# Will this change to a Trainium2 kernel pass its check?

The kernel runs 3 model parts in a row (electra, cnx2, lstm) on the 8 cores of one Trainium2 chip. It is written with Tile and Bass and kept as a source tree under src/, which a build step joins into one file. The check builds it, runs it in the instruction-level simulator with the race detector on, and compares the outputs with a reference. The source before the change passes.

## The change

~~~diff
--- a/src/common/views.py
+++ b/src/common/views.py
@@ -8,4 +8,7 @@
 def repeat(ap, count):
     dims = [list(d) for d in ap.ap]
     return bass.AP(ap.tensor, ap.offset, [dims[0], [0, count], *dims[1:]])
+def edges(ap, halo):
+    part, k, n = (list(d) for d in ap.ap)
+    return bass.AP(ap.tensor, ap.offset, [part, k, [n[0] * (n[1] - halo), 2], [n[0], halo]])
 
--- a/src/electra/layer.py
+++ b/src/electra/layer.py
@@ -1,4 +1,5 @@
 from src.cnx2 import prepare as cnx2
+from src.common.pe import spin
 from src.electra import attend, ffn, leave, loads, qkv, rows
 from src.lstm import prepare as lstm
 def run(env, s, small, behind_mix, by_pool):
@@ -18,4 +19,5 @@
     leave.turn(env, s, marks)
     cnx2.cols(env, s, 1, (2, 0))
     lstm.initial(env, s, (2, 1))
+    spin(env, s, (3, 1), 1)
 
--- a/src/electra/leave.py
+++ b/src/electra/leave.py
@@ -1,9 +1,11 @@
 from concourse import mybir
 from concourse.alu_op_type import AluOpType as Op
 from src.common.exchange import Mail
-from src.common.pe import spin, transpose
-from src.electra.config import A_ROWS, B_ROWS, HALO, KEEP, WIN
+from src.common.pe import transpose
+from src.common.views import edges, repeat, spread
+from src.electra.config import A_ROWS, B_ROWS, D, HALO, KEEP, WIN
 Act = mybir.ActivationFunctionType
+QUARTER = D // 4
 def turn(env, s, marks):
     nc, a, ident, col, pe, act, dve, xb = env.nc, env.arena, env.arena["ident"], env.arena["col_a"], s.pe, s.act, s.dve, env.arena["c_xb"]
     for k in range(4):
@@ -11,7 +13,6 @@
         ps = s.take(bank)[:, 0:WIN]
         dve.hold(nc.tensor, marks[k])
         m = pe(transpose(env, ps, a["e_nx"][0:WIN, 128 * k:128 * k + 128], ident[0:WIN, 0:WIN]))
-        spin(env, s, (3, 1), 0 if k < 3 else 3)
         if k % 2:
             pe.hold(nc.scalar, m)
             s.give(bank, act, act(nc.scalar.activation(xb[:, k, :], ps, Act.Identity, bias=col[:, 12 + k:13 + k], scale=col[:, 8 + k:9 + k])))
@@ -21,9 +22,8 @@
     act.hold(nc.vector, act.n)
     dve.hold(nc.vector, dve.n)
     s.need(nc.vector, "edge")
-    for i, edge in enumerate((slice(0, HALO), slice(WIN - HALO, WIN))):
-        dve(nc.vector.tensor_scalar(out=xb[:, 0:4, edge], in0=xb[:, 0:4, edge], scalar1=a["edge"][:, i:i + 1], scalar2=None, op0=Op.mult))
-    s.note("c_xb", (dve, dve.n))
+    rim, mask = edges(xb[:, 0:4, :], HALO), repeat(spread(a["edge"][:], HALO), 4)
+    s.note("c_xb", (dve, dve(nc.vector.tensor_tensor(out=rim, in0=rim, in1=mask, op=Op.mult))))
     s.done(pe, pe.n, "e_nx")
     s.done(act, act.n, "col_a")
     s.done(dve, dve.n, "col_a")
@@ -32,14 +32,13 @@
         self.env, self.mail, self.i = env, Mail(env, "e_y0"), 0
     def quarter(self, s):
         i, self.i = self.i, self.i + 1
-        a, cols = self.env.arena, slice(128 * i, 128 * i + 128)
+        a, cols = self.env.arena, slice(QUARTER * i, QUARTER * i + QUARTER)
         s.need(self.env.nc.gpsimd, "e_y0")
-        self.mail.send(self.env, a["e_y0all"][:, :, cols], a["e_y0"][:, cols], "repeat", "R p f -> S p R f", shared=True)
-        if i == 3:
-            self.mail.close(s, ["e_y0all"], ["e_y0"])
-def store(env):
-    nc, a, y = env.nc, env.arena, env.outs[0]
-    al = a["e_y0all"]
+        m = self.mail.send(self.env, a[f"e_y0all{i}"][:], a["e_y0"][:, cols], "repeat", "R p f -> S p R f", shared=True)
+        s.done(self.mail.arrived, m, f"e_y0all{i}")
+        s.done(self.mail.sent, self.mail.sent.n, "e_y0")
+def store(env, i):
+    nc, al, y = env.nc, env.arena[f"e_y0all{i}"], env.outs[0][:, QUARTER * i:QUARTER * i + QUARTER]
     nc.sync.dma_start(out=y[256:640, :].rearrange("(r p) d -> p r d", p=B_ROWS), in_=al[HALO:HALO + B_ROWS, :, :])
     nc.sync.dma_start(out=y[0:256, :].rearrange("(r p) d -> p r d", p=A_ROWS), in_=al[WIN:KEEP, :, :])
 
--- a/src/electra/plan.py
+++ b/src/electra/plan.py
@@ -23,5 +23,5 @@
 ]
 ROWS = [("e_rows", (1, 6, D), BF16)]
 KEPT = [("e_y0", (KEEP, D), BF16)]
-SHARED = [("e_y0all", (KEEP, HEADS, D), BF16)]
+SHARED = [(f"e_y0all{i}", (KEEP, HEADS, D // 4), BF16) for i in range(4)]
 
--- a/src/lstm/layer.py
+++ b/src/lstm/layer.py
@@ -10,7 +10,7 @@
 from src.lstm.recur import Recurrence
 Act = mybir.ActivationFunctionType
 FILL = {
-    0: "spin 3", 1: "rows 0, columns, spin 4", 2: "rows 1, rows 2, bias, gain 0 6, spin 1", 3: "sums 0 6, gain 6 12, spin 3", 4: "0.project, spin 2, 0.flip",
+    0: "spin 3", 1: "rows 0, columns, spin 4", 2: "rows 1, bias, gain 0 6, spin 2", 3: "sums 0 6, gain 6 12, rows 2, spin 1", 4: "0.project, spin 2, 0.flip",
     5: "sums 6 12, spin 2", 6: "0.up 0 6, spin 2", 7: "0.up 6 12, spin 2", 8: "0.turn, 1.project, spin 1, 1.flip", 9: "0.down 0 1", 10: "0.down 2, 1.up 0 5",
     11: "1.up 5 12",
 }
@@ -18,7 +18,7 @@
 TAIL = """2.keep 11, 2.project, spin 1, 2.flip, 2.share_x 0, 2.share_x 1, 1.turn, 0.total, sqrt, 1.down 0 1 2, after x1_2, 1.share_parts, 0.share_out,
     2.up 0 6, 2.up 6 12, 2.finish, 2.share_parts, 1.total, after precv2, 1.share_out, spin 9, 2.total, 2.share_out"""
 RESIDUAL = {2: 0, 5: 1, 7: 2}
-STORES = {5: "e_y0all", 10: "l_y1r"}
+STORES = {**{4 + i: f"e_y0all{i}" for i in range(4)}, **{8 + t: f"l_y1r{t}" for t in range(3)}}
 class Stages:
     def __init__(self, env, s, posts, y0):
         self.env, self.s, self.posts, self.share = env, s, posts, y0
@@ -39,7 +39,7 @@
     def gain(self, a, b):
         prepare.mlp_gain(self.env, self.s, range(a, b))
     def sums(self, a, b):
-        prepare.mlp_sums(self.env, self.s, range(a, b), (2, 1))
+        prepare.mlp_sums(self.env, self.s, range(a, b), (3, 0))
     def sqrt(self):
         tables.warm(self.env, self.s, Act.Sqrt)
     def y0(self):
--- a/src/lstm/plan.py
+++ b/src/lstm/plan.py
@@ -21,6 +21,6 @@
     ("l_psend", (128, 2, H), BF16), ("l_precv", (128, 3, 8, UNITS), BF16),
     ("l_own", (128, 2, UNITS), BF16), ("l_diag", (128, 128), BF16),
 ]
-STORED = [("l_y1r", (128, 3, 768), BF16)]
+STORED = [(f"l_y1r{t}", (128, 768), BF16) for t in range(3)]
 SHARED = [(f"l_out{g}", (128, 8, UNITS), BF16) for g in range(3)]
 
--- a/src/lstm/post.py
+++ b/src/lstm/post.py
@@ -22,7 +22,7 @@
     def residual(self):
         a, g, r, row = self.a, self.g, self.r, BATCH * self.steps[0]
         rows = slice(row % 128, row % 128 + r)
-        src = a["l_y1r"][rows, row // 128, bass.ds(self.env.pid["pool"] % 4 * UNITS, UNITS)]
+        src = a[f"l_y1r{row // 128}"][rows, bass.ds(self.env.pid["pool"] % 4 * UNITS, UNITS)]
         self.s.need(self.nc.gpsimd, f"l_y1r{row // 128}")
         self.before("xo_made", self.nc.gpsimd, 2)
         if rows.start:
--- a/src/lstm/rows.py
+++ b/src/lstm/rows.py
@@ -22,11 +22,11 @@
         for k in range(3):
             mm = transpose(env, ps[:, 128 * k:128 * k + 128], a["y1t"][:, 3 * h + k, 128 * t:128 * t + 128], a["ident"][:])
         s.pe.hold(nc.scalar, s.pe(mm))
-        c = s.act(nc.scalar.activation(a["l_y1r"][:, t, 384 * h:384 * h + 384], ps[:, 0:384], Act.Copy))
+        c = s.act(nc.scalar.activation(a[f"l_y1r{t}"][:, 384 * h:384 * h + 384], ps[:, 0:384], Act.Copy))
         s.give((2, h), s.act, c)
     s.note(f"l_y1r{t}", (s.act, c))
     s.done(s.pe, s.pe.n, "y1t", "ident")
-    s.done(s.act, c, "l_y1r")
-def store(env):
-    env.nc.sync.dma_start(out=env.outs[1].rearrange("(t p) c -> p t c", p=128), in_=env.arena["l_y1r"][:])
+    s.done(s.act, c, f"l_y1r{t}")
+def store(env, t):
+    env.nc.sync.dma_start(out=env.outs[1][128 * t:128 * t + 128, :].rearrange("p (n c) -> p n c", c=256), in_=env.arena[f"l_y1r{t}"][:].rearrange("p (n c) -> p n c", c=256))
 
--- a/src/schedule.py
+++ b/src/schedule.py
@@ -34,12 +34,14 @@
                     lambda i: ((lloads.state(env), cloads.small(env, 1)), ())[i])
         pauses = [w0[1:] + thin("sp", 14, 22), w1[0:1] + w_in[1:3], w1[1:] + w_in[3:5] + thin("sp", 30, 32), w_in[5:6] + thin("sp", 22, 30), w_in[6:8] + up[0:3], []]
         cnx2.run(env, s, pauses, {p: lambda banks, g=g: lprepare.join(env, s, g, banks) for g, p in enumerate((2, 3, 4, 5))})
-        posts = lstm.run(env, s, [up[3:5], lloads.mlp_small(env) + up[5:6], up[6:8], wo[0:4], wo[4:8], md[0:1], [], md[1:3], md[3:5], md[5:6]])
+        posts = lstm.run(env, s, [up[3:5], lloads.mlp_small(env) + up[5:6], up[6:8], wo[0:4], wo[4:8], *([m] for m in md)])
         banks = [b[:] for b in env.arena.banks]
         for line in (s.pe, s.act, s.dve):
             s.done(line, line.n, *banks)
-    leave.store(env)
-    lrows.store(env)
+    for i in range(4):
+        leave.store(env, i)
+    for t in range(3):
+        lrows.store(env, t)
     for p in posts:
         p.store()
 
~~~

## Review

The change splits e_y0all and l_y1r into several tiles, moves spins and rows 2, changes the bank of sums and regroups the last loads. How does layer.py sequence its steps, and what does it do at the end of each store?

~~~text
$ cat -n src/lstm/layer.py | sed -n '1,80p'
1	from concourse import mybir
2	from src.common import tables
3	from src.common.exchange import Mail
4	from src.common.pe import linger, spin
5	from src.electra import leave
6	from src.lstm import prepare, rows
7	from src.lstm.config import STEPS, TILES
8	from src.lstm.last import Last
9	from src.lstm.post import Post
10	from src.lstm.recur import Recurrence
11	Act = mybir.ActivationFunctionType
12	FILL = {
13	    0: "spin 3", 1: "rows 0, columns, spin 4", 2: "rows 1, rows 2, bias, gain 0 6, spin 1", 3: "sums 0 6, gain 6 12, spin 3", 4: "0.project, spin 2, 0.flip",
14	    5: "sums 6 12, spin 2", 6: "0.up 0 6, spin 2", 7: "0.up 6 12, spin 2", 8: "0.turn, 1.project, spin 1, 1.flip", 9: "0.down 0 1", 10: "0.down 2, 1.up 0 5",
15	    11: "1.up 5 12",
16	}
17	LEE = {1: "y0", 2: "y0", 3: "y0", 4: "y0", 5: "0.share_x 0", 6: "0.share_x 1", 9: "1.share_x 0", 10: "1.share_x 1", 11: "0.share_parts"}
18	TAIL = """2.keep 11, 2.project, spin 1, 2.flip, 2.share_x 0, 2.share_x 1, 1.turn, 0.total, sqrt, 1.down 0 1 2, after x1_2, 1.share_parts, 0.share_out,
19	    2.up 0 6, 2.up 6 12, 2.finish, 2.share_parts, 1.total, after precv2, 1.share_out, spin 9, 2.total, 2.share_out"""
20	RESIDUAL = {2: 0, 5: 1, 7: 2}
21	STORES = {5: "e_y0all", 10: "l_y1r"}
22	class Stages:
23	    def __init__(self, env, s, posts, y0):
24	        self.env, self.s, self.posts, self.share = env, s, posts, y0
25	    def __call__(self, names):
26	        for name, *args in (n.split() for n in names.split(",") if n.strip()):
27	            tile, _, what = name.rpartition(".")
28	            getattr(self.posts[int(tile)] if tile else self, what)(*(int(x) if x.isdigit() else x for x in args))
29	    def after(self, name):
30	        self.s.need(self.env.nc.gpsimd, name)
31	    def spin(self, n):
32	        spin(self.env, self.s, (1, 0), n)
33	    def rows(self, t):
34	        rows.turn(self.env, self.s, t)
35	    def columns(self):
36	        prepare.mlp_columns(self.env, self.s)
37	    def bias(self):
38	        prepare.mlp_bias(self.env, self.s)
39	    def gain(self, a, b):
40	        prepare.mlp_gain(self.env, self.s, range(a, b))
41	    def sums(self, a, b):
42	        prepare.mlp_sums(self.env, self.s, range(a, b), (2, 1))
43	    def sqrt(self):
44	        tables.warm(self.env, self.s, Act.Sqrt)
45	    def y0(self):
46	        self.share.quarter(self.s)
47	def run(env, s, loads):
48	    mails = {n: Mail(env, f"l_{n}") for n in ("x00", "x01", "x10", "x11", "p0", "p1", "p2", "o0", "o1", "o2")}
49	    posts = [(Last if g == 2 else Post)(env, s, g, steps, [mails[f"x{g % 2}{h}"] for h in range(2)], mails[f"p{g}"], mails[f"o{g}"]) for g, steps in enumerate(TILES)]
50	    rec, y0 = Recurrence(env, s), leave.Share(env)
51	    stages, stores = Stages(env, s, posts, y0), []
52	    env.stream.issue(s, loads[0], gate=s.board["y1_sent"][0])
53	    tables.warm(env, s, Act.Sigmoid)
54	    rows.gather(env, s, 0, 1)
55	    for i in range(STEPS):
56	        step(env, s, rec, posts, i, stages)
57	        env.stream.issue(s, loads[i + 1] if i + 1 < len(loads) else [], gate=(s.dve, rec.copied))
58	        if i in STORES:
59	            stores.append(rec.mails[i % 2].sent)
60	            s.done(stores[-1], stores[-1].n, STORES[i])
61	    rec.close()
62	    rec.mails[(STEPS - 1) % 2].arrived.hold(env.nc.vector, rec.arrived[STEPS])
63	    stages(TAIL)
64	    for p, line in zip(posts, (posts[-1].p_mail.sent, posts[-1].o_mail.sent)):
65	        stores.append(line)
66	        s.done(line, line.n, f"l_out{p.g}")
67	    s.settle(env.nc.scalar, *(p.o_mail.arrived for p in posts), y0.mail.arrived, *stores)
68	    return posts
69	def step(env, s, rec, posts, i, stages):
70	    nc = env.nc
71	    if i == 0:
72	        env.stream.hold(nc.tensor, "l_bin", "l_wback")
73	        s.need(nc.tensor, "l_start", "l_win")
74	        rec.bias(0)
75	        rec.gates_h(0, stop=False)
76	        spin(env, s, (1, 0), 6)
77	        linger(env, s, (1, 0), s.board["y1_sent"][0], 2)
78	        for h in range(2):
79	            s.need(nc.tensor, f"y1t{h}")
80	            mm = rec.gates_x(0, range(3 * h, 3 * h + 3), stop=h == 1)
~~~

The change shows Mail used by leave.py. Which files are in src, so that the synchronisation classes can be opened?

~~~text
$ wc -l src/*
     1 src/NAME
   206 src/build.py
    10 src/cnx2/config.py
    70 src/cnx2/conv.py
    72 src/cnx2/ffn.py
    46 src/cnx2/finish.py
    55 src/cnx2/layer.py
    10 src/cnx2/loads.py
    17 src/cnx2/plan.py
    26 src/cnx2/prepare.py
    43 src/cnx2/response.py
    29 src/common/arena.py
    23 src/common/columns.py
    31 src/common/constants.py
    17 src/common/env.py
    28 src/common/exchange.py
    15 src/common/fold.py
    61 src/common/lines.py
    19 src/common/map.py
    23 src/common/norm.py
    10 src/common/pe.py
    43 src/common/stream.py
     6 src/common/tables.py
    10 src/common/views.py
     7 src/common/waits.py
    97 src/electra/attend.py
     8 src/electra/config.py
    73 src/electra/ffn.py
    20 src/electra/layer.py
    44 src/electra/leave.py
    30 src/electra/loads.py
    26 src/electra/plan.py
    62 src/electra/qkv.py
    70 src/electra/rows.py
    10 src/lstm/config.py
    78 src/lstm/last.py
   102 src/lstm/layer.py
    31 src/lstm/loads.py
    25 src/lstm/plan.py
   205 src/lstm/post.py
    89 src/lstm/prepare.py
    76 src/lstm/recur.py
    31 src/lstm/rows.py
    13 src/main.py
    44 src/schedule.py
  2012 total
~~~

layer.py lines 57 to 60 tie a store to rec.mails[i % 2].sent. What do hold, need, note, done, take and give do in lines.py?

~~~text
$ cat -n src/common/lines.py | sed -n '1,61p'
1	from contextlib import contextmanager
2	from src.common.waits import Waits
3	class Line:
4	    def __init__(self, tc, name, step=1, fresh=False):
5	        self.sem, self.step, self.n, self.name = tc.alloc_semaphore(name, fresh=fresh), step, 0, name
6	        self.wait = Waits(self.sem)
7	    def __call__(self, inst):
8	        inst.then_inc(self.sem, self.step)
9	        self.n += self.step
10	        return self.n
11	    def hold(self, engine, mark):
12	        self.wait(engine, mark)
13	class Section:
14	    def __init__(self, env, done):
15	        self.env, self.done_at, self.board, self.credit, self.settled = env, done, {}, {}, set()
16	        self.pe, self.act, self.dve, self.pool = env.lines
17	    def done(self, line, mark, *names):
18	        whole = [self.env.arena[n][:] if isinstance(n, str) else self.env.arena.pair_of(n) for n in names]
19	        self.done_at.setdefault((line.sem, mark), []).extend(whole)
20	    def settle(self, engine, *keep):
21	        last, kept = {}, {line.sem.num for line in (*self.env.lines, *keep)}
22	        for line in self.env.transfers:
23	            if line.n and line.sem.num not in kept:
24	                last[line.sem.num] = (line.sem, line.n)
25	                self.settled.add(line.sem.num)
26	        for sem, mark in self.env.stream.ends():
27	            last[sem.num] = (sem, mark)
28	        for sem, mark in last.values():
29	            engine.wait_ge(sem, mark)
30	        dropped = [self.done_at.pop(key) for key in list(self.done_at) if key[0].num in last]
31	        listed = {t.tensor.name for tensors in self.done_at.values() for t in tensors}
32	        bare = {t.tensor.name: t for tensors in dropped for t in tensors if t.tensor.name not in listed}
33	        self.done_at.setdefault((self.pe.sem, self.pe.n), []).extend(bare.values())
34	    def close_lines(self):
35	        for line in (*self.env.lines, *self.env.transfers):
36	            if line.n and line.sem.num not in self.settled:
37	                self.done_at.setdefault((line.sem, line.n), [])
38	    def note(self, name, *marks):
39	        self.board[name] = marks
40	    def need(self, engine, *names):
41	        for name in names:
42	            for line, mark in self.board[name]:
43	                line.hold(engine, mark)
44	    def meet(self, *engines):
45	        for engine in engines:
46	            for line in self.env.lines:
47	                line.hold(engine, line.n)
48	    def give(self, bank, line, mark):
49	        self.credit[bank] = (line, mark)
50	    def take(self, bank):
51	        if bank in self.credit:
52	            line, mark = self.credit.pop(bank)
53	            line.hold(self.env.nc.tensor, mark)
54	        return self.env.arena.banks[bank[0]][:, bank[1], :]
55	@contextmanager
56	def section(env, name):
57	    done = {}
58	    with env.tc.tile_critical(name=name, done=done):
59	        sec = Section(env, done)
60	        yield sec
61	        sec.close_lines()
~~~

lines.py lines 17 to 19 and 48 to 53 showed done as a release map keyed by semaphore and mark, and take as the only wait a bank gets from its credit in those lines. What do Mail.send and Mail.close do, and what does send return?

~~~text
$ cat -n src/common/exchange.py | sed -n '1,28p'
1	from src.common.lines import Line
2	ARRIVED = 16
3	class Mail:
4	    def __init__(self, env, name, renew=False):
5	        self.name, self.renew, self.outs = name, renew, []
6	        self.arrived = Line(env.tc, f"{name}_in", ARRIVED, fresh=True)
7	        env.transfers.append(self.arrived)
8	        self.own(env)
9	    def own(self, env):
10	        self.sent = Line(env.tc, f"{self.name}_out{len(self.outs) or ''}", env.nc.gpsimd.remote_dma_broadcast_local_sem_inc)
11	        self.outs.append(self.sent)
12	        env.transfers.append(self.sent)
13	    def send(self, env, dst, src, kind, pattern, shared=False, **sizes):
14	        if self.renew and self.sent.n:
15	            self.own(env)
16	        env.nc.gpsimd.remote_dma_broadcast_einops(dst, src, self.arrived.sem, self.sent.sem, sizes=sizes or None, **{kind: pattern})
17	        self.arrived.n += ARRIVED * (2 if shared else 1)
18	        self.sent.n += self.sent.step
19	        return self.arrived.n
20	    def close(self, s, dst, src):
21	        s.done(self.arrived, self.arrived.n, *dst)
22	        for sent in self.outs:
23	            s.done(sent, sent.n, *src)
24	def hello(env, s):
25	    a, mail = env.arena, Mail(env, "hello")
26	    s.need(env.nc.gpsimd, "half")
27	    mail.send(env, a["hello"][:].rearrange("p (r f) -> p r f", f=1), a["half"][0:1, 0:1], "repeat", "R p f -> S p R f")
28	    mail.close(s, ["hello"], ["half"])
~~~

exchange.py lines 16 to 19 show the arrived count raised 32 per shared send, and send returns that count. In recur.py, how do the recurrence mails order the cores?

~~~text
$ cat -n src/lstm/recur.py | sed -n '1,76p'
1	from concourse import mybir
2	from concourse.alu_op_type import AluOpType as Op
3	from src.common.arena import BF16
4	from src.common.exchange import Mail
5	from src.lstm.config import BATCH, CT, SLOTS, STEPS, V, XK, weight_slot
6	Act = mybir.ActivationFunctionType
7	G = 4 * V
8	class Recurrence:
9	    def __init__(self, env, s):
10	        self.env, self.s, self.mails = env, s, [Mail(env, f"l_h{i}", renew=True) for i in range(2)]
11	        self.arrived = {}
12	    def bank(self, i):
13	        return self.env.arena.banks[0][:, i % 2, 0:G]
14	    def gates(self, i, lhs, w, slots, start=False, stop=False):
15	        ps = self.bank(i)
16	        for c in slots:
17	            for j in range(CT):
18	                mm = self.env.nc.tensor.matmul(ps[BATCH * j:BATCH * j + BATCH, :].rearrange("p (g v) -> p g v", g=4), lhsT=lhs(c),
19	                                               rhs=w(c)[:, :, V * j:V * j + V], start=start and c == 0, stop=stop and c == slots[-1])
20	        return mm
21	    def bias(self, i):
22	        a = self.env.arena
23	        self.s.take((0, i % 2))
24	        return self.gates(i, lambda c: a["ones"][0:1, 0:BATCH], lambda c: a["l_bin"][:], [0], start=True)
25	    def gates_x(self, i, slots=range(XK), stop=False):
26	        a = self.env.arena
27	        return self.gates(i, lambda c: a["y1t"][:, c, BATCH * i:BATCH * i + BATCH], lambda c: a["l_win"][:, c, :, :], slots, stop=stop)
28	    def gates_h(self, i, stop=True):
29	        a, nc = self.env.arena, self.env.nc
30	        if i in self.arrived:
31	            self.mails[(i - 1) % 2].arrived.hold(nc.tensor, self.arrived[i])
32	        mm = self.gates(i, lambda c: a["l_hT"][:, i, BATCH * c:BATCH * c + BATCH], lambda c: a["l_wback"][:, weight_slot(c), :, :], range(SLOTS), stop=stop)
33	        self.ready = self.s.pe(mm) if stop else None
34	    def cell(self, i):
35	        s, nc, a = self.s, self.env.nc, self.env.arena
36	        ps, gc, m2 = self.bank(i), a["l_gc"], a["l_m"]
37	        iff = a["l_if"][:, i % 2, :]
38	        s.pe.hold(nc.scalar, self.ready)
39	        s.act(nc.scalar.activation(gc[:, 0:V], ps[:, 2 * V:3 * V], Act.Tanh))
40	        m = s.act(nc.scalar.activation(iff, ps[:, 0:2 * V], Act.Sigmoid))
41	        s.act.hold(nc.vector, m)
42	        self.terms = s.dve(nc.vector.tensor_tensor(out=a["l_t"][:], in0=iff, in1=gc[:], op=Op.mult))
43	        self.out_gate = s.act(nc.scalar.activation(a["l_o"][:], ps[:, 3 * V:4 * V], Act.Sigmoid))
44	        s.give((0, i % 2), s.act, self.out_gate)
45	        mail = self.mails[i % 2]
46	        mail.sent.hold(nc.vector, mail.sent.n)
47	        if i + 1 < STEPS:
48	            s.dve.hold(nc.vector, s.dve(nc.vector.tensor_tensor(out=m2[:], in0=iff, in1=gc[:], op=Op.mult)))
49	            s.dve(nc.vector.tensor_tensor(out=gc[:, V:2 * V], in0=m2[:, 0:V], in1=m2[:, V:2 * V], op=Op.add))
50	    def share(self, i):
51	        env, s, nc, a = self.env, self.s, self.env.nc, self.env.arena
52	        oT, cT = s.take((1, 1)).bitcast(BF16)[0:V, 0:128], s.take((1, 0))[0:V, 0:128]
53	        hs, mail, ident = a["l_hs"][:, i % 2, :], self.mails[i % 2], a["ident"]
54	        s.dve.hold(nc.tensor, self.terms)
55	        nc.tensor.matmul(cT, lhsT=a["l_t"][:, 0:V], rhs=ident[:], start=True, stop=False)
56	        m = s.pe(nc.tensor.matmul(cT, lhsT=a["l_t"][:, V:2 * V], rhs=ident[:], start=False, stop=True))
57	        s.act.hold(nc.tensor, self.out_gate)
58	        self.turned = s.pe(nc.tensor.transpose(oT, a["l_o"][:], ident[:]))
59	        s.pe.hold(nc.scalar, m)
60	        t = s.act(nc.scalar.activation(a["l_tc"][:], cT, Act.Tanh))
61	        s.give((1, 0), s.act, t)
62	        s.pe.hold(nc.vector, self.turned)
63	        s.act.hold(nc.vector, t)
64	        m = s.dve(nc.vector.tensor_tensor(out=hs, in0=oT, in1=a["l_tc"][:], op=Op.mult))
65	        s.give((1, 1), s.dve, m)
66	        s.dve.hold(nc.gpsimd, m)
67	        self.copied = m
68	        dst = a["l_hT"][:, i + 1, :].rearrange("p (k f) -> p k f", k=3)
69	        self.arrived[i + 1] = mail.send(env, dst, hs, "repeat", "R (k q) f -> S (q R) k f", k=3, q=16)
70	    def close(self):
71	        s = self.s
72	        s.done(s.pe, s.pe.n, "l_hT", "l_wback", "l_win", "y1t", "l_bin", "ones", "l_t", "l_o")
73	        s.done(s.act, s.act.n, "l_if", "l_o", "l_gc", "l_tc")
74	        s.done(s.dve, s.dve.n, "l_if", "l_o", "l_gc", "l_m", "l_tc", "l_t", "l_hs")
75	        for mail in self.mails:
76	            mail.close(s, ["l_hT"], ["l_hs"])
~~~

recur.py line 10 makes the h mails with renew=True, so by exchange.py lines 14 and 15 each send after a mail's first gets a new sent semaphore. The earlier read of layer.py stopped at line 80, inside step. How does the rest of step place the LEE and FILL entries around the recurrence?

~~~text
$ cat -n src/lstm/layer.py | sed -n '69,102p'
69	def step(env, s, rec, posts, i, stages):
70	    nc = env.nc
71	    if i == 0:
72	        env.stream.hold(nc.tensor, "l_bin", "l_wback")
73	        s.need(nc.tensor, "l_start", "l_win")
74	        rec.bias(0)
75	        rec.gates_h(0, stop=False)
76	        spin(env, s, (1, 0), 6)
77	        linger(env, s, (1, 0), s.board["y1_sent"][0], 2)
78	        for h in range(2):
79	            s.need(nc.tensor, f"y1t{h}")
80	            mm = rec.gates_x(0, range(3 * h, 3 * h + 3), stop=h == 1)
81	        rec.ready = s.pe(mm)
82	        rec.cell(0)
83	        rec.share(0)
84	        rows.gather(env, s, 1, 8)
85	        s.need(nc.tensor, "y1t0", "y1t1")
86	    else:
87	        rec.gates_h(i)
88	        for e in (nc.vector, nc.gpsimd):
89	            rec.mails[(i - 1) % 2].arrived.hold(e, rec.arrived[i])
90	        next(p for p in posts if i - 1 in p.steps).keep(i - 1)
91	        stages(LEE.get(i, ""))
92	        rec.cell(i)
93	    if i + 1 < STEPS:
94	        rec.bias(i + 1)
95	        rec.gates_x(i + 1)
96	    if i:
97	        rec.share(i)
98	    stages(FILL[i])
99	    if i + 1 < STEPS:
100	        linger(env, s, (1, 0), (rec.mails[i % 2].sent, rec.mails[i % 2].sent.n), 1)
101	    if i in RESIDUAL:
102	        posts[RESIDUAL[i]].residual()
~~~

Quarter sends share one arrived count. Which pages of docs explain the done map and a wait on a semaphore that a later broadcast raises too?

~~~text
$ grep -rnE 'done=|done map|early|sent twice|another sender|semaphore race|SemaphoreRace|intermediate|out of order|remote_sem' docs
(library or docs, not printed)
~~~

The docs grep pointed to 02-tile.md lines 118 to 160 for critical sections and to 05-dma-engines.md line 152, which warns that two transfers in flight on one semaphore can pass a wait before the first has landed. What are the rules of the done map?

~~~text
$ cat -n docs/trainium-docs/programming-models/02-tile.md | sed -n '116,164p'
(library or docs, not printed)
~~~

How does that page treat a wait on a partial count when several transfers share a semaphore?

~~~text
$ cat -n docs/trainium-docs/engines/05-dma-engines.md | sed -n '146,160p'
(library or docs, not printed)
~~~

05-dma-engines.md line 152 says a partial wait on a semaphore shared by transfers in flight can pass early; by 02-tile.md line 147 a tile listed under several keys counts as finished once all of them are reached. In post.py, which waits does residual put before reading l_y1r?

~~~text
$ cat -n src/lstm/post.py | sed -n '1,75p'
1	from concourse import bass, mybir
2	from concourse.alu_op_type import AluOpType as Op
3	from src.common import norm
4	from src.common.pe import transpose
5	from src.lstm.config import BATCH, EPS, MID, SLOTS, UNITS, weight_slot
6	Act = mybir.ActivationFunctionType
7	HALF = UNITS // 2
8	RINGS = {"project": (3, 1), "flip": (2, 0), "up": (3, 0), "turn": (2, 1), "down": ((3, 0), (2, 0), (2, 1)), "total": (3, 1)}
9	class Post:
10	    banks, root = RINGS, "pool"
11	    def __init__(self, env, s, g, steps, x_mails, p_mail, o_mail):
12	        self.env, self.s, self.g, self.a, self.nc, self.steps = env, s, g, env.arena, env.nc, steps
13	        self.r, self.ring = BATCH * len(steps), g % 2
14	        self.x_mails, self.p_mail, self.o_mail = x_mails, p_mail, o_mail
15	    def note(self, key, *marks):
16	        self.s.note(f"{key}{self.g}", *marks)
17	    def need(self, engine, *keys):
18	        self.s.need(engine, *(f"{key}{self.g}" for key in keys))
19	    def before(self, key, engine, n=1):
20	        if self.g >= n:
21	            self.s.need(engine, f"{key}{self.g - n}")
22	    def residual(self):
23	        a, g, r, row = self.a, self.g, self.r, BATCH * self.steps[0]
24	        rows = slice(row % 128, row % 128 + r)
25	        src = a["l_y1r"][rows, row // 128, bass.ds(self.env.pid["pool"] % 4 * UNITS, UNITS)]
26	        self.s.need(self.nc.gpsimd, f"l_y1r{row // 128}")
27	        self.before("xo_made", self.nc.gpsimd, 2)
28	        if rows.start:
29	            self.s.pool.hold(self.nc.gpsimd, self.s.pool.n)
30	        self.note("xres", (self.s.pool, self.s.pool(self.nc.gpsimd.tensor_copy(out=a["l_xres"][0:r, self.ring, :], in_=src))))
31	        if rows.start:
32	            self.s.pool.hold(self.nc.gpsimd, self.s.pool.n)
33	        self.s.done(self.s.pool, self.s.pool.n, "l_xres")
34	    def bias(self, ps, name, cols=slice(0, UNITS)):
35	        a = self.a
36	        self.env.stream.hold(self.nc.tensor, name)
37	        self.nc.tensor.matmul(ps, lhsT=a["ones"][0:1, 0:ps.shape[0]], rhs=a[name][:, cols], start=True, stop=False)
38	    def keep(self, step):
39	        a, s, k = self.a, self.s, BATCH * self.steps.index(step)
40	        if k == 0:
41	            self.before("kept_read", self.nc.vector)
42	        m = s.dve(self.nc.vector.tensor_copy(out=a["l_tr"][:, :, k:k + BATCH], in_=a["l_hT"][:, step + 1, :].rearrange("p (c b) -> p c b", b=BATCH)))
43	        self.note("kept", (s.dve, m))
44	        s.done(s.dve, m, "l_tr", "l_hT")
45	    def project(self):
46	        a, nc, s, g, r = self.a, self.nc, self.s, self.g, self.r
47	        bank, xo = self.banks["project"], a["l_xo"][0:r, g, :]
48	        ps = s.take(bank)[0:r, 0:UNITS]
49	        self.env.stream.hold(nc.tensor, "l_wo")
50	        self.bias(ps, "l_bo")
51	        self.need(nc.tensor, "kept")
52	        for c in range(SLOTS):
53	            mm = nc.tensor.matmul(ps, lhsT=a["l_tr"][:, c, 0:r], rhs=a["l_wo"][:, weight_slot(c), :], start=False, stop=c == SLOTS - 1)
54	        m = s.pe(mm)
55	        self.note("kept_read", (s.pe, m))
56	        s.pe.hold(nc.vector, m)
57	        self.need(nc.vector, "xres")
58	        self.before("flipped", nc.vector, 2)
59	        self.before("x_sent", nc.vector, 2)
60	        x = [s.dve(nc.vector.tensor_tensor(out=out, in0=ps, in1=a["l_xres"][0:r, self.ring, :], op=Op.add)) for out in (a["l_xs"][0:r, self.ring, :], xo)]
61	        s.give(bank, s.dve, x[1])
62	        self.note("xs", (s.dve, x[0]))
63	        self.note("xo_made", (s.dve, x[1]))
64	        s.dve.hold(nc.vector, x[1])
65	        st = s.dve(nc.vector.bn_stats(out=a["l_st"][0:r, self.ring, :], in_=xo))
66	        self.note("st", (s.dve, st))
67	        s.done(s.pe, m, "l_hT", "l_tr", "l_wo", "l_bo", "ones")
68	        s.done(s.dve, st, "l_xres", "l_xo", "l_st", "l_xs")
69	    def flip(self):
70	        a, nc, s, r = self.a, self.nc, self.s, self.r
71	        ps, xs = s.take(self.banks["flip"]), a["l_xs"][0:r, self.ring, :]
72	        self.need(nc.tensor, "xs")
73	        for h in range(2):
74	            mm = transpose(self.env, ps[0:HALF, r * h:r * h + r], xs[:, HALF * h:HALF * h + HALF], a["ident"][0:r, 0:r])
75	        m = s.pe(mm)
~~~

The bank of mlp_sums changes from (2, 1) to (3, 0) and rows 2 moves behind the gains. In prepare.py, what does mlp_sums do with its bank?

~~~text
$ cat -n src/lstm/prepare.py | sed -n '30,89p'
30	def join(env, s, g, banks):
31	    nc, a, w = env.nc, env.arena, env.arena["l_win"]
32	    env.stream.hold(nc.tensor, "l_win", first=2 * g + 2)
33	    for c, bank in enumerate(banks):
34	        ps = s.take(bank)[:, PAD:PAD + 2 * UNITS].rearrange("p (k u) -> p k u", k=2)
35	        for h in range(2):
36	            mm = nc.tensor.matmul(ps, lhsT=a["ident"][:], rhs=w[:, XK * h + 2 * c:XK * h + 2 * c + 2, g, :], start=h == 0, stop=h == 1)
37	        m, out = s.pe(mm), w[:, 2 * c:2 * c + 2, g, :]
38	        if c == 1:
39	            s.pe.hold(nc.scalar, m)
40	            s.give(bank, s.act, s.act(nc.scalar.activation(out, ps, Act.Copy)))
41	        else:
42	            s.pe.hold(nc.vector, m)
43	            s.give(bank, s.dve, s.dve(nc.vector.tensor_copy(out=out, in_=ps)))
44	    s.note("l_win", (s.dve, s.dve.n), (s.act, s.act.n))
45	    s.done(s.dve, s.dve.n, "l_win")
46	    s.done(s.act, s.act.n, "l_win")
47	def mlp_columns(env, s):
48	    nc, a = env.nc, env.arena
49	    env.stream.hold(nc.vector, "l_stage")
50	    out, src = a["l_staged"], a["l_stage"]
51	    s.dve(nc.vector.tensor_copy(out=out[:], in_=src[:]))
52	    s.dve.hold(nc.vector, s.dve.n)
53	    m = s.dve(nc.vector.tensor_copy(out=out[0:2 * SLOTS, :].rearrange("n (q r) -> n q r", r=8), in_=src[0:2 * SLOTS, :].rearrange("n (r q) -> n q r", r=8)))
54	    s.dve.hold(nc.tensor, m)
55	    s.done(s.dve, m, "l_stage")
56	    columns.turn(env, s, "l_staged", 27, (3, 1), "l_col", "l_colb")
57	def mlp_bias(env, s):
58	    nc, a, col, colb = env.nc, env.arena, env.arena["l_col"], env.arena["l_colb"]
59	    env.stream.hold(nc.tensor, "l_wmup")
60	    s.need(nc.tensor, "l_colb")
61	    m = fold.bias(env, s, a["l_wmup"], SLOTS, 3, colb[:, 12:24], col[:, 24:27], a["l_bmup"][:], (3, 1))
62	    s.note("l_bmup", (s.dve, m), (s.pe, s.pe.n))
63	    s.done(s.pe, s.pe.n, "l_colb")
64	def mlp_gain(env, s, ks):
65	    nc, a = env.nc, env.arena
66	    for e in (nc.scalar, nc.vector):
67	        s.need(e, "l_bmup", "l_colb")
68	    for k in ks:
69	        w, col = a["l_wmup"][:, k, :], a["l_col"][:, k:k + 1]
70	        if k % 2:
71	            m = s.act(nc.scalar.activation(w, w, Act.Copy, scale=col))
72	        else:
73	            m2 = s.dve(nc.vector.tensor_scalar_mul(w, w, col))
74	    s.note("l_wmup", (s.act, m), (s.dve, m2))
75	    s.done(s.act, m, "l_wmup", "l_col")
76	    s.done(s.dve, m2, "l_wmup", "l_col")
77	def mlp_sums(env, s, ks, bank):
78	    nc, a = env.nc, env.arena
79	    ps = (s.take(bank) if ks[0] == 0 else a.banks[bank[0]][:, bank[1], :])[:, 0:MID]
80	    s.need(nc.tensor, "l_wmup")
81	    for k in ks:
82	        mm = nc.tensor.matmul(ps, lhsT=a["ones"][:], rhs=a["l_wmup"][:, k, :], start=k == 0, stop=k == SLOTS - 1)
83	    if ks[-1] == SLOTS - 1:
84	        s.pe.hold(nc.vector, s.pe(mm))
85	        m = s.dve(nc.vector.tensor_scalar(out=a["l_sums"][:], in0=ps, scalar1=-1.0, scalar2=None, op0=Op.mult))
86	        s.give(bank, s.dve, m)
87	        s.note("l_sums", (s.dve, m))
88	        s.done(s.pe, s.pe.n, "ones", "l_wmup")
89	        s.done(s.dve, m, "l_sums")
~~~

prepare.py lines 77 to 89 keep the sums bank open from step 3 to step 5, and rows 2 takes (2, 0) and (2, 1) by rows.py, so the move to (3, 0) matters; residual needs the noted y1r tile. The open hazard is the count of leave.py's one arrived semaphore. Which result does the check give?

## Verdict

1. The change splits e_y0all and l_y1r, stores each part separately, moves rows 2, and moves the sums bank from (2, 1) to (3, 0).
2. Banks: sums are open from step 3 to step 5. RINGS gives (3, 0) to up from step 6, and prepare.py line 86 gives the bank back before. Closed for these users.
3. Each residual needs the note of its l_y1r tile (post.py line 26). Rows 2, now at step 3, still comes before the residuals of steps 5 and 7. Closed.
4. Before, e_y0all was released at the final count of e_y0_in, 4 sends of 32 (exchange.py line 17), so every increment was needed.
5. Now quarter i is released at 32(i + 1) on that same semaphore. Each core sends the next quarter one step later (LEE); the recurrence mails that gate it prove h arrivals, on other semaphores, and no line read waits for a quarter's arrival before the next is sent.
6. A quick core's quarter 1 can meet the wait at 32 while another core's quarter 0 is in flight; 05-dma-engines.md line 152 names this. The second key, the local h sent count, does not count the arrivals of the quarters. This weighs most: likely reported as a semaphore race.

Forecast: semaphore race.

## The check

~~~text
tile_stack_electra_cnx2_lstm.py: 43 modules, 1856 lines
E   concourse.bass_interp.WorkerRaceCondition: Worker process crashed during simulation: 1 (exit code 1), 2 (exit code 1), 3 (exit code 1), 4 (exit code 1), 5 (exit code 1), 6 (exit code 1), 7 (exit code 1), 8 (exit code 1)
E   Worker 1 raised bass_rust.SemaphoreRace: SP (I-3951) waits for semaphore $171 e_y0_in >= 32, which can be met by core 0 (I-1988) (incremented it to 4), core 2 (I-1988) (incremented it to 8), core 1 (I-1988) (incremented it to 12), core 6 (I-1988) (incremented it to 16), core 7 (I-1988) (incremented it to 20), core 5 (I-1988) (incremented it to 24), core 4 (I-1988) (incremented it to 28), core 3 (I-1988) (incremented it to 32) and also by core 5 (I-2477) (incremented it to 100), core 1 (I-2477) (incremented it to 104), core 7 (I-2477) (incremented it to 108), core 6 (I-2477) (incremented it to 112), core 4 (I-2477) (incremented it to 116), core 3 (I-2477) (incremented it to 120), core 0 (I-2477) (incremented it to 124), core 2 (I-2477) (incremented it to 128): on hardware the wait may pass after either.
E   (The other workers' errors are in this exception's `raised`, and on stderr.)
1 failed
~~~

## Finding the cause

The check named SP's wait for e_y0_in at 32, met by increments of I-1988 to 32 and of I-2477 from 100 to 128. A semaphore per quarter needs more ids. Which ids and semaphore names does check.log print, and does it name another wait?

~~~text
$ grep -rnE 'raised|semaphores? |fresh' check.log
29:bass_rust.SemaphoreRace: SP (I-3951) waits for semaphore $171 e_y0_in >= 32, which can be met by core 1 (I-1988) (incremented it to 4), core 2 (I-1988) (incremented it to 8), core 6 (I-1988) (incremented it to 12), core 0 (I-1988) (incremented it to 16), core 7 (I-1988) (incremented it to 20), core 5 (I-1988) (incre
43:bass_rust.SemaphoreRace: SP (I-3951) waits for semaphore $171 e_y0_in >= 32, which can be met by core 2 (I-1988) (incremented it to 4), core 1 (I-1988) (incremented it to 8), core 6 (I-1988) (incremented it to 12), core 0 (I-1988) (incremented it to 16), core 7 (I-1988) (incremented it to 20), core 5 (I-1988) (incre
57:bass_rust.SemaphoreRace: SP (I-3951) waits for semaphore $171 e_y0_in >= 32, which can be met by core 6 (I-1988) (incremented it to 4), core 2 (I-1988) (incremented it to 8), core 1 (I-1988) (incremented it to 12), core 0 (I-1988) (incremented it to 16), core 7 (I-1988) (incremented it to 20), core 5 (I-1988) (incre
71:bass_rust.SemaphoreRace: SP (I-3951) waits for semaphore $171 e_y0_in >= 32, which can be met by core 2 (I-1988) (incremented it to 4), core 1 (I-1988) (incremented it to 8), core 6 (I-1988) (incremented it to 12), core 0 (I-1988) (incremented it to 16), core 7 (I-1988) (incremented it to 20), core 5 (I-1988) (incre
85:bass_rust.SemaphoreRace: SP (I-3951) waits for semaphore $171 e_y0_in >= 32, which can be met by core 2 (I-1988) (incremented it to 4), core 1 (I-1988) (incremented it to 8), core 6 (I-1988) (incremented it to 12), core 0 (I-1988) (incremented it to 16), core 7 (I-1988) (incremented it to 20), core 5 (I-1988) (incre
99:bass_rust.SemaphoreRace: SP (I-3951) waits for semaphore $171 e_y0_in >= 32, which can be met by core 2 (I-1988) (incremented it to 4), core 1 (I-1988) (incremented it to 8), core 6 (I-1988) (incremented it to 12), core 0 (I-1988) (incremented it to 16), core 5 (I-1988) (incremented it to 20), core 7 (I-1988) (incre
113:bass_rust.SemaphoreRace: SP (I-3951) waits for semaphore $171 e_y0_in >= 32, which can be met by core 2 (I-1988) (incremented it to 4), core 1 (I-1988) (incremented it to 8), core 6 (I-1988) (incremented it to 12), core 0 (I-1988) (incremented it to 16), core 7 (I-1988) (incremented it to 20), core 5 (I-1988) (incr
127:bass_rust.SemaphoreRace: SP (I-3951) waits for semaphore $171 e_y0_in >= 32, which can be met by core 0 (I-1988) (incremented it to 4), core 2 (I-1988) (incremented it to 8), core 1 (I-1988) (incremented it to 12), core 6 (I-1988) (incremented it to 16), core 7 (I-1988) (incremented it to 20), core 5 (I-1988) (incr
142:E   Worker 1 raised bass_rust.SemaphoreRace: SP (I-3951) waits for semaphore $171 e_y0_in >= 32, which can be met by core 0 (I-1988) (incremented it to 4), core 2 (I-1988) (incremented it to 8), core 1 (I-1988) (incremented it to 12), core 6 (I-1988) (incremented it to 16), core 7 (I-1988) (incremented it to 20), c
143:E   (The other workers' errors are in this exception's `raised`, and on stderr.)
~~~

Which lines of src allocate or free semaphores, and which use the mail of the quarters or the y0 share?

~~~text
$ grep -rnE 'alloc_semaphore|free_semaphores|Line\(|y0\.mail|self\.mail\b|y0\b|leave\.Share' src
src/electra/plan.py:25:KEPT = [("e_y0", (KEEP, D), BF16)]
src/electra/leave.py:32:        self.env, self.mail, self.i = env, Mail(env, "e_y0"), 0
src/electra/leave.py:36:        s.need(self.env.nc.gpsimd, "e_y0")
src/electra/leave.py:37:        m = self.mail.send(self.env, a[f"e_y0all{i}"][:], a["e_y0"][:, cols], "repeat", "R p f -> S p R f", shared=True)
src/electra/leave.py:38:        s.done(self.mail.arrived, m, f"e_y0all{i}")
src/electra/leave.py:39:        s.done(self.mail.sent, self.mail.sent.n, "e_y0")
src/electra/ffn.py:66:    m = pool(nc.gpsimd.tensor_tensor(out=a["e_y0"][:], in0=a["e_nx"][:], in1=vec[:, 1, :], op=Op.mult))
src/electra/ffn.py:68:    s.note("e_y0", (pool, pool(nc.gpsimd.tensor_tensor(out=a["e_y0"][:], in0=a["e_y0"][:], in1=vec[:, 2, :], op=Op.add))))
src/electra/ffn.py:72:    s.done(pool, pool.n, "e_vec", "e_bias", "e_x1", "e_nx", "e_y0")
src/common/lines.py:5:        self.sem, self.step, self.n, self.name = tc.alloc_semaphore(name, fresh=fresh), step, 0, name
src/common/stream.py:10:        self.ring = [env.tc.alloc_semaphore(f"load{i}") for i in range(RING)]
src/common/stream.py:24:            sem = self.env.tc.alloc_semaphore(f"own{self.own}")
src/common/env.py:9:        self.lines = [Line(tc, n) for n in ("pe", "act", "dve", "pool")]
src/common/exchange.py:6:        self.arrived = Line(env.tc, f"{name}_in", ARRIVED, fresh=True)
src/common/exchange.py:10:        self.sent = Line(env.tc, f"{self.name}_out{len(self.outs) or ''}", env.nc.gpsimd.remote_dma_broadcast_local_sem_inc)
src/lstm/layer.py:17:LEE = {1: "y0", 2: "y0", 3: "y0", 4: "y0", 5: "0.share_x 0", 6: "0.share_x 1", 9: "1.share_x 0", 10: "1.share_x 1", 11: "0.share_parts"}
src/lstm/layer.py:23:    def __init__(self, env, s, posts, y0):
src/lstm/layer.py:24:        self.env, self.s, self.posts, self.share = env, s, posts, y0
src/lstm/layer.py:45:    def y0(self):
src/lstm/layer.py:50:    rec, y0 = Recurrence(env, s), leave.Share(env)
src/lstm/layer.py:51:    stages, stores = Stages(env, s, posts, y0), []
src/lstm/layer.py:67:    s.settle(env.nc.scalar, *(p.o_mail.arrived for p in posts), y0.mail.arrived, *stores)
~~~

The edit will touch the Share class of leave.py, as the change left it. What are its present lines?

~~~text
$ cat -n src/electra/leave.py | sed -n '1,44p'
1	from concourse import mybir
2	from concourse.alu_op_type import AluOpType as Op
3	from src.common.exchange import Mail
4	from src.common.pe import transpose
5	from src.common.views import edges, repeat, spread
6	from src.electra.config import A_ROWS, B_ROWS, D, HALO, KEEP, WIN
7	Act = mybir.ActivationFunctionType
8	QUARTER = D // 4
9	def turn(env, s, marks):
10	    nc, a, ident, col, pe, act, dve, xb = env.nc, env.arena, env.arena["ident"], env.arena["col_a"], s.pe, s.act, s.dve, env.arena["c_xb"]
11	    for k in range(4):
12	        bank = (1 + k // 2, k % 2)
13	        ps = s.take(bank)[:, 0:WIN]
14	        dve.hold(nc.tensor, marks[k])
15	        m = pe(transpose(env, ps, a["e_nx"][0:WIN, 128 * k:128 * k + 128], ident[0:WIN, 0:WIN]))
16	        if k % 2:
17	            pe.hold(nc.scalar, m)
18	            s.give(bank, act, act(nc.scalar.activation(xb[:, k, :], ps, Act.Identity, bias=col[:, 12 + k:13 + k], scale=col[:, 8 + k:9 + k])))
19	        else:
20	            pe.hold(nc.vector, m)
21	            s.give(bank, dve, dve(nc.vector.tensor_scalar(out=xb[:, k, :], in0=ps, scalar1=col[:, 8 + k:9 + k], scalar2=col[:, 12 + k:13 + k], op0=Op.mult, op1=Op.add)))
22	    act.hold(nc.vector, act.n)
23	    dve.hold(nc.vector, dve.n)
24	    s.need(nc.vector, "edge")
25	    rim, mask = edges(xb[:, 0:4, :], HALO), repeat(spread(a["edge"][:], HALO), 4)
26	    s.note("c_xb", (dve, dve(nc.vector.tensor_tensor(out=rim, in0=rim, in1=mask, op=Op.mult))))
27	    s.done(pe, pe.n, "e_nx")
28	    s.done(act, act.n, "col_a")
29	    s.done(dve, dve.n, "col_a")
30	class Share:
31	    def __init__(self, env):
32	        self.env, self.mail, self.i = env, Mail(env, "e_y0"), 0
33	    def quarter(self, s):
34	        i, self.i = self.i, self.i + 1
35	        a, cols = self.env.arena, slice(QUARTER * i, QUARTER * i + QUARTER)
36	        s.need(self.env.nc.gpsimd, "e_y0")
37	        m = self.mail.send(self.env, a[f"e_y0all{i}"][:], a["e_y0"][:, cols], "repeat", "R p f -> S p R f", shared=True)
38	        s.done(self.mail.arrived, m, f"e_y0all{i}")
39	        s.done(self.mail.sent, self.mail.sent.n, "e_y0")
40	def store(env, i):
41	    nc, al, y = env.nc, env.arena[f"e_y0all{i}"], env.outs[0][:, QUARTER * i:QUARTER * i + QUARTER]
42	    nc.sync.dma_start(out=y[256:640, :].rearrange("(r p) d -> p r d", p=B_ROWS), in_=al[HALO:HALO + B_ROWS, :, :])
43	    nc.sync.dma_start(out=y[0:256, :].rearrange("(r p) d -> p r d", p=A_ROWS), in_=al[WIN:KEEP, :, :])
~~~

The number of ids bounds the extra semaphores. Which docs lines state how many semaphores a core has and how many a kernel may take?

~~~text
$ grep -rnE '[0-9]+ (hardware )?semaphores|semaphore (ids|pool|limit|budget)' docs
(library or docs, not printed)
~~~

leave.py lines 32 to 39 send all quarters through one mail, and layer.py line 67 keeps its arrived semaphore. The docs lines give 256 semaphores per core; how many remain was not shown. Does a mail per quarter cure the race and still fit the semaphores?

The message names SP's wait for e_y0_in >= 32, met by the eight increments of I-1988 that end at 32 and also by those of I-2477 that end at 128. leave.py line 32 makes one Mail for all quarters, exchange.py line 17 adds 32 per shared send, and the changed line 38 of leave.py releases e_y0all0 at the first count, 32, where the old code released e_y0all at the final 4 x 32 = 128. The recurrence arrivals that pace the four sends are counted on other semaphores, so no wait on e_y0_in separates one quarter's increments from the next. The separate release in quarter() set it off. A Mail for each quarter separates the counts; settle in layer.py line 67 is then given the four arrived semaphores to keep.

~~~diff
--- a/src/electra/leave.py
+++ b/src/electra/leave.py
@@ -29,14 +29,13 @@
     s.done(dve, dve.n, "col_a")
 class Share:
     def __init__(self, env):
-        self.env, self.mail, self.i = env, Mail(env, "e_y0"), 0
+        self.env, self.mails, self.i = env, [Mail(env, f"e_y0{i}") for i in range(4)], 0
     def quarter(self, s):
         i, self.i = self.i, self.i + 1
         a, cols = self.env.arena, slice(QUARTER * i, QUARTER * i + QUARTER)
         s.need(self.env.nc.gpsimd, "e_y0")
-        m = self.mail.send(self.env, a[f"e_y0all{i}"][:], a["e_y0"][:, cols], "repeat", "R p f -> S p R f", shared=True)
-        s.done(self.mail.arrived, m, f"e_y0all{i}")
-        s.done(self.mail.sent, self.mail.sent.n, "e_y0")
+        self.mails[i].send(self.env, a[f"e_y0all{i}"][:], a["e_y0"][:, cols], "repeat", "R p f -> S p R f", shared=True)
+        self.mails[i].close(s, [f"e_y0all{i}"], ["e_y0"])
 def store(env, i):
     nc, al, y = env.nc, env.arena[f"e_y0all{i}"], env.outs[0][:, QUARTER * i:QUARTER * i + QUARTER]
     nc.sync.dma_start(out=y[256:640, :].rearrange("(r p) d -> p r d", p=B_ROWS), in_=al[HALO:HALO + B_ROWS, :, :])
--- a/src/lstm/layer.py
+++ b/src/lstm/layer.py
@@ -64,7 +64,7 @@
     for p, line in zip(posts, (posts[-1].p_mail.sent, posts[-1].o_mail.sent)):
         stores.append(line)
         s.done(line, line.n, f"l_out{p.g}")
-    s.settle(env.nc.scalar, *(p.o_mail.arrived for p in posts), y0.mail.arrived, *stores)
+    s.settle(env.nc.scalar, *(p.o_mail.arrived for p in posts), *(m.arrived for m in y0.mails), *stores)
     return posts
 def step(env, s, rec, posts, i, stages):
     nc = env.nc
~~~

Each quarter's store waits for the full count 32 of its own semaphore, which one send of each core raises, so the semaphore race on e_y0_in should go. The kernel likely passes; the risks left are the number of semaphores and a race that the first error hid.

~~~text
tile_stack_electra_cnx2_lstm.py: 43 modules, 1855 lines
Relative error of output 0 in the simulator: 4.166e-03
Relative error of output 1 in the simulator: 5.172e-03
Relative error of output 2 in the simulator: 6.201e-03
1 passed
~~~

The fix was run again with one part left out at a time (lines of the changed kernel):
- src/electra/leave.py:32: needed; without it: E   AttributeError: 'electra_leave__Share' object has no attribute 'mails'. Did you mean: 'mail'?
- src/electra/leave.py:37: needed; without it: E   AttributeError: 'electra_leave__Share' object has no attribute 'mail'. Did you mean: 'mails'?
- src/lstm/layer.py:67: needed; without it: E   AttributeError: 'electra_leave__Share' object has no attribute 'mail'. Did you mean: 'mails'?

## Why

In src/electra/leave.py the change lists e_y0all0 at count 32 of e_y0_in, while one Mail still carries all four quarters and raises that semaphore to 128. The check raised SemaphoreRace: SP's wait for e_y0_in >= 32 can be met by the increments of I-1988, which end at 32, and also by those of I-2477, which end at 128. With a Mail per quarter and the four arrived semaphores kept in settle, the kernel passed. That patch also splits the sent semaphore, and the runs with one part left out stopped on an AttributeError, so no run isolates the arrived semaphores.

To carry away: releasing the quarters at the final count of their arrived semaphore held, with one semaphore for all four or one for each, whereas releasing the first quarter at the first of four counts on a shared one failed.

Read before the verdict: src/lstm/layer.py:1-80, src/common/lines.py:1-61, src/common/exchange.py:1-28, src/lstm/recur.py:1-76, src/lstm/layer.py:69-102, docs/trainium-docs/programming-models/02-tile.md:116-164, docs/trainium-docs/engines/05-dma-engines.md:146-160, src/lstm/post.py:1-75, src/lstm/prepare.py:30-89.
